# Will this change to a Trainium2 kernel pass its check?

The kernel runs 3 model parts in a row (vith, minicpm2, bitnet) on the 8 cores of one Trainium2 chip. It is written with Tile and Bass and kept as a source tree under src/, which a build step joins into one file. The check builds it, runs it in the instruction-level simulator with the race detector on, and compares the outputs with a reference. The source before the change passes.

## The change

~~~diff
--- a/src/common/stream.py
+++ b/src/common/stream.py
@@ -1,6 +1,7 @@
 from src.common.weave import Wait
 RING = 12
-PART = 5120
+PART = 330_000
+AHEAD = 3
 SPARE = 36 * 1024
 class Load:
     def __init__(self, region, kind, *args, **more):
@@ -16,12 +17,17 @@
     def need(self, *regions):
         while any(r not in self.k.kept for r in regions):
             yield Wait(0.5)
-    def send(self, tile, copies):
+    def send(self, tile, copies, ahead=AHEAD):
         sem = self.ring[self.count % RING]
         self.count += 1
+        sp = self.k.nc.sync
         with self.k.tc.tile_critical(name=f"load_{self.count}", done={(sem, 16 * len(copies)): [tile]}):
-            for out, in_ in copies:
-                self.k.nc.sync.dma_start(out=out, in_=in_).then_inc(sem, 16)
+            for n, (out, in_) in enumerate(copies):
+                if n >= ahead:
+                    sp.wait_ge(sem, 16 * (n - ahead + 1))
+                sp.dma_start(out=out, in_=in_).then_inc(sem, 16)
+            if len(copies) > 1 and ahead == AHEAD:
+                sp.wait_ge(sem, 16 * (len(copies) - 1))
     def by_core(self, region, name, rows, tiles):
         w = self.k.ins[name]
         t = self._tile(region, [rows, 8 * tiles, w.shape[1]])
@@ -39,7 +45,7 @@
     def _tile(self, region, shape):
         return self.k.arena.tile(region, shape, self.k.bf16, top=True)
     def _by_tiles(self, t, rows, out, in_):
-        n, tiles = max(1, PART // (2 * out.shape[2])), out.shape[1]
+        n, tiles = max(1, PART // (2 * rows * out.shape[2])), out.shape[1]
         cuts = [(a, min(a + n, tiles)) for a in range(0, tiles, n)]
         return [(out[:, a:b, :], in_[:, a:b, :]) for a, b in cuts]
     def natural(self, region, names, rows=128):
@@ -64,7 +70,7 @@
         for l in range(2):
             for j in range(4):
                 src = w[d // 8 * (2 * j + l) : d // 8 * (2 * j + l + 1), :].rearrange("(e b) c -> e b c", b=nb)
-                copies.append((t[32 * j : 32 * j + 32, nb * l : nb * l + nb, :], src))
+                copies += self._by_tiles(t, 32, t[32 * j : 32 * j + 32, nb * l : nb * l + nb, :], src)
         self.send(t, copies)
         return t
 
--- a/src/vith/mid.py
+++ b/src/vith/mid.py
@@ -18,8 +18,8 @@
     x1d = k.sbuf(f"v.x1d{g.tag}", [128, g.n, e], F32)
     nc.vector.tensor_tensor(out=x1d[:], in0=x1[:], in1=k.own["vith_b_down"].unsqueeze(1).to_broadcast([128, g.n, e]), op=ALU.add)
     x1e = k.kept[f"v.x1e{g.tag}"] = k.sbuf(f"v.x1e{g.tag}", [128, g.n, SHARE], F32)
-    for to, at, from_, col, n in pieces():
-        nc.scalar.dma_start(out=x1e[16 * to : 16 * to + 16, :, at : at + n], in_=x1d[16 * from_ : 16 * from_ + 16, :, col : col + n])
+    rows = lambda o: slice(16 * o, 16 * o + 16)
+    k.stream.send(x1e, [(x1e[rows(to), :, at : at + n], x1d[rows(from_), :, col : col + n]) for to, at, from_, col, n in pieces()], ahead=16)
 def pieces():
     out, e, f = [], D // 8, 0
     while f < WIDE:
--- a/src/vith/start.py
+++ b/src/vith/start.py
@@ -18,12 +18,7 @@
     nc = k.nc
     mv = norms.moments(k, f"v.st{i}", x, D, 5)
     hn = k.sbuf(f"v.hn{i}", [128, D])
-    if i % 2:
-        nc.gpsimd.tensor_scalar(out=hn[:], in0=x[:], scalar1=mv[:, 0:1], scalar2=mv[:, 1:2], op0=ALU.subtract, op1=ALU.mult)
-    else:
-        shift = mv[:, 0:1]
-        nc.vector.scalar_tensor_tensor(out=shift, in0=shift, scalar=-1.0, in1=mv[:, 1:2], op0=ALU.mult, op1=ALU.mult)
-        nc.scalar.activation(out=hn[:], in_=x[:], func=ACT.Identity, scale=mv[:, 1:2], bias=shift)
+    nc.vector.tensor_scalar(out=hn[:], in0=x[:], scalar1=mv[:, 0:1], scalar2=mv[:, 1:2], op0=ALU.subtract, op1=ALU.mult)
     return hn
 def _turned(k, i, hn):
     nc, gains, biases = k.nc, k.packed["vith_g_a"], k.packed["vith_b_a"]
~~~

## Review

How are the ring semaphores, the count, the tile_critical block and the callers of send set up in src/common/stream.py before the change?

~~~text
$ cat -n src/common/stream.py | sed -n '1,80p'
1	from src.common.weave import Wait
2	RING = 12
3	PART = 5120
4	SPARE = 36 * 1024
5	class Load:
6	    def __init__(self, region, kind, *args, **more):
7	        self.region, self.kind, self.args, self.more = region, kind, args, more
8	class Stream:
9	    def __init__(self, k, loads):
10	        self.k, self.count, self.pending = k, 0, list(loads)
11	        self.ring = [k.tc.alloc_semaphore(f"load{n}") for n in range(RING)]
12	    def pump(self):
13	        while self.pending and self.k.arena.fits(self.pending[0].region, SPARE):
14	            x = self.pending.pop(0)
15	            self.k.kept[x.region] = getattr(self, x.kind)(x.region, *x.args, **x.more)
16	    def need(self, *regions):
17	        while any(r not in self.k.kept for r in regions):
18	            yield Wait(0.5)
19	    def send(self, tile, copies):
20	        sem = self.ring[self.count % RING]
21	        self.count += 1
22	        with self.k.tc.tile_critical(name=f"load_{self.count}", done={(sem, 16 * len(copies)): [tile]}):
23	            for out, in_ in copies:
24	                self.k.nc.sync.dma_start(out=out, in_=in_).then_inc(sem, 16)
25	    def by_core(self, region, name, rows, tiles):
26	        w = self.k.ins[name]
27	        t = self._tile(region, [rows, 8 * tiles, w.shape[1]])
28	        src = w[:, :].rearrange("(r p m) c -> p r m c", p=rows, m=tiles)
29	        self.send(t, [(t[:rows, tiles * r : tiles * r + tiles, :], src[:, r, :, :]) for r in range(8)])
30	        return t
31	    def keys(self, region, name):
32	        return self._cache(region, self.k.ins[name][:, :, :, :].rearrange("j h s e -> (j h s) e").rearrange("(p n) e -> p n e", p=128))
33	    def values(self, region, name):
34	        return self._cache(region, self.k.ins[name][:, :, :, :].rearrange("j h s e -> s (j h) e"))
35	    def _cache(self, region, src):
36	        t = self._tile(region, list(src.shape))
37	        self.send(t, self._by_tiles(t, 128, t[:], src))
38	        return t
39	    def _tile(self, region, shape):
40	        return self.k.arena.tile(region, shape, self.k.bf16, top=True)
41	    def _by_tiles(self, t, rows, out, in_):
42	        n, tiles = max(1, PART // (2 * out.shape[2])), out.shape[1]
43	        cuts = [(a, min(a + n, tiles)) for a in range(0, tiles, n)]
44	        return [(out[:, a:b, :], in_[:, a:b, :]) for a, b in cuts]
45	    def natural(self, region, names, rows=128):
46	        from_ = [self.k.ins[n] for n in names]
47	        tiles, widths = from_[0].shape[0] // rows, [w.shape[1] for w in from_]
48	        t, at, copies = self._tile(region, [rows, tiles, sum(widths)]), 0, []
49	        for w, n in zip(from_, widths):
50	            copies += self._by_tiles(t, rows, t[:rows, :, at : at + n], w[:, :].rearrange("(t p) c -> p t c", p=rows))
51	            at += n
52	        self.send(t, copies)
53	        return t
54	    def packed(self, region, name):
55	        w = self.k.ins[name]
56	        t = self._tile(region, [128, w.shape[0] // 128, w.shape[1]])
57	        self.send(t, self._by_tiles(t, 128, t[:], w[:, :].rearrange("(p t) c -> p t c", p=128)))
58	        return t
59	    def grouped(self, region, name):
60	        w = self.k.ins[name]
61	        d, n = w.shape
62	        nb = d // 256
63	        t, copies = self._tile(region, [128, 2 * nb, n]), []
64	        for l in range(2):
65	            for j in range(4):
66	                src = w[d // 8 * (2 * j + l) : d // 8 * (2 * j + l + 1), :].rearrange("(e b) c -> e b c", b=nb)
67	                copies.append((t[32 * j : 32 * j + 32, nb * l : nb * l + nb, :], src))
68	        self.send(t, copies)
69	        return t
~~~

The change replaces scalar-queue copies in src/vith/mid.py by one send with ahead 16. What are the shapes, the pieces and the readers and writers of x1d and x1e there?

~~~text
$ cat -n src/vith/mid.py | sed -n '1,60p'
1	from src.common import norms, owner
2	from src.common.kit import ALU, F32
3	from src.common.layer import SHARE, WIDE
4	from src.common.weave import Wait
5	from src.common.weave_cost import LANDED, OUT
6	from src.vith.config import CFG, D
7	def run(k, g):
8	    nc, e = k.nc, CFG.e
9	    yield from k.stream.need("v.wo", "v.xresf", "m.turn")
10	    yield Wait(LANDED)
11	    mz = owner.turned_mix(k, CFG, g)
12	    sums = k.sbuf(f"v.sum{g.tag}", [128, g.n], F32)
13	    yield from owner.output_product(k, CFG, g, mz, k.kept["v.wo"], k.kept[f"v.xres{g.tag}"], sums[:])
14	    x1 = k.kept[f"v.x1{g.tag}"]
15	    yield Wait(OUT)
16	    h = yield from norms.own_layer_norm(k, CFG, g, "v.n2", x1, sums[:], k.own["vith_g_m"], k.own["vith_b_m"], D)
17	    owner.gather_turned(k, CFG, g, "h2", h)
18	    x1d = k.sbuf(f"v.x1d{g.tag}", [128, g.n, e], F32)
19	    nc.vector.tensor_tensor(out=x1d[:], in0=x1[:], in1=k.own["vith_b_down"].unsqueeze(1).to_broadcast([128, g.n, e]), op=ALU.add)
20	    x1e = k.kept[f"v.x1e{g.tag}"] = k.sbuf(f"v.x1e{g.tag}", [128, g.n, SHARE], F32)
21	    for to, at, from_, col, n in pieces():
22	        nc.scalar.dma_start(out=x1e[16 * to : 16 * to + 16, :, at : at + n], in_=x1d[16 * from_ : 16 * from_ + 16, :, col : col + n])
23	def pieces():
24	    out, e, f = [], D // 8, 0
25	    while f < WIDE:
26	        to, at = divmod(f, SHARE)
27	        from_, col = divmod(f % D, e)
28	        n = min(SHARE - at, e - col)
29	        out.append((to, at, from_, col, n))
30	        f += n
31	    return out
~~~

stream.py lines 2, 11 and 20 to 24 show a ring of 12 semaphores, a done map of 16 per copy, and no wait_ge or clear of the body's own inside the block. What do the documentation pages say of tile_critical, done, and waits on a semaphore that several DMAs raise?

~~~text
$ grep -rnE 'tile_critical|done=|then_inc|wait_ge' docs
(library or docs, not printed)
~~~

mid.py lines 23 to 31 depend on WIDE, SHARE and D. Where are these constants, v.x1e, v.x1d and v.hn placed and read in src/?

~~~text
$ grep -rnE 'WIDE\b|SHARE\b|v\.x1e|v\.x1d|v\.hn|v\.xt|v\.st|^D\b|^D,|D = ' src
src/minicpm2/config.py:2:D, HEADS, WIDTH, HIDDEN = 1536, 24, 64, 3840
src/minicpm2/plan.py:2:from src.common.layer import SHARE, WIDE
src/minicpm2/plan.py:19:        *[(f"m.part{i}", WIDE * 2, mlp) for i in g.tiles], *[(f"m.got{i}", 8 * SHARE * 2, mlp) for i in g.tiles],
src/minicpm2/plan.py:20:        (f"m.y{t}", n * SHARE * 2, (f"out.m{t}", "b.norm") if t == "f" else (f"out.m{t}",)),
src/minicpm2/enter.py:8:    yield from down.sum_shares(k, VITH, g, k.kept[f"v.x1e{g.tag}"])
src/schedule.py:32:PACKED = b_config.PACKED
src/schedule.py:63:LEAD = [
src/common/down.py:3:from src.common.layer import SHARE, WIDE
src/common/down.py:8:    got = k.kept[f"{c.tag}.got{g.tag}"] = k.traffic.receive(g.tag, [[128, 8, SHARE]] * g.n)
src/common/down.py:10:        part = k.sbuf(f"{c.tag}.part{i}", [128, WIDE])
src/common/down.py:17:            if b == 0 and c.d < WIDE:
src/common/down.py:18:                transpose.copy(k, "dve", part[:, c.d :], part[:, : WIDE - c.d])
src/common/down.py:26:    y = k.kept[f"{c.tag}.y{g.tag}"] = k.sbuf(f"{c.tag}.y{g.tag}", [128, g.n, SHARE])
src/common/down.py:28:        ps = k.bank(g, [128, SHARE])
src/common/down.py:32:        yield pe(8, SHARE)
src/common/weave_cost.py:1:LANDED = 5.0
src/common/layer.py:2:WIDE = 1536
src/common/layer.py:3:SHARE = WIDE // 8
src/common/consts.py:3:MASKED = -1e30
src/common/exchange.py:5:HELD = {"x": 5120}
src/vith/norm.py:10:        x_t = k.sbuf(f"v.xt{i}", [128, D])
src/vith/norm.py:14:        mean, rstd = norms.layer_norm_rows(k, f"v.st{i}", x_t, 128, D)
src/vith/norm.py:15:        hn = k.sbuf(f"v.hn{i % 2}", [128, D])
src/vith/config.py:2:D, HEADS, WIDTH, HIDDEN = 1280, 16, 80, 5120
src/vith/config.py:16:PACKED = [("vith_g_a", D), ("vith_b_a", D)]
src/vith/start.py:8:    k.kept["v.x"] = [k.sbuf(f"v.xt{i}", [128, D]) for i in range(4)]
src/vith/start.py:19:    mv = norms.moments(k, f"v.st{i}", x, D, 5)
src/vith/start.py:20:    hn = k.sbuf(f"v.hn{i}", [128, D])
src/vith/plan.py:2:from src.common.layer import SHARE, WIDE
src/vith/plan.py:14:        (f"v.x1d{t}", n * E * 4, mlp), (f"v.x1e{t}", n * SHARE * 4, mlp),
src/vith/plan.py:16:        *[(f"v.part{i}", WIDE * 2, mlp) for i in g.tiles], *[(f"v.got{i}", 8 * SHARE * 2, mlp) for i in g.tiles],
src/vith/plan.py:17:        (f"v.y{t}", n * SHARE * 2, (*end, f"out.v{t}")),
src/vith/plan.py:20:    *[(f"v.xt{i}", 2 * D, ("start",)) for i in range(4)], *[(f"v.hn{i}", 2 * D, ("start",)) for i in range(4)],
src/vith/plan.py:21:    *[(f"v.st{i}", 128, ("start",)) for i in range(4)], ("v.packed", 8 * KT, ("start",)), ("v.packed16", 4 * KT, ("start",)),
src/vith/mid.py:3:from src.common.layer import SHARE, WIDE
src/vith/mid.py:18:    x1d = k.sbuf(f"v.x1d{g.tag}", [128, g.n, e], F32)
src/vith/mid.py:20:    x1e = k.kept[f"v.x1e{g.tag}"] = k.sbuf(f"v.x1e{g.tag}", [128, g.n, SHARE], F32)
src/vith/mid.py:25:    while f < WIDE:
src/vith/mid.py:26:        to, at = divmod(f, SHARE)
src/vith/mid.py:28:        n = min(SHARE - at, e - col)
(43 lines in all)
~~~

With D 1280, WIDE 1536 and SHARE 192 printed, 16 piece starts arise in mid.py, so the ahead of 16 there likely adds no wait. The documentation grep pointed to 02-tile.md lines 118 to 140: what does a critical section with done do at entry, at exit and with its semaphores?

~~~text
$ cat -n docs/trainium-docs/programming-models/02-tile.md | sed -n '76,155p'
(library or docs, not printed)
~~~

The documentation grep pointed to 05-dma-engines.md lines 131, 145 and 427: in which order do DMAs of one SP queue complete and raise a semaphore?

~~~text
$ cat -n docs/trainium-docs/engines/05-dma-engines.md | sed -n '128,182p'
(library or docs, not printed)
~~~

stream.py takes its loads as a list of Load objects. Which regions, kinds and input names do they give?

~~~text
$ grep -rnE 'Load\(|LOADS|load\w* =' src
src/main.py:11:        k.stream = Stream(k, schedule.LOADS)
src/minicpm2/weights.py:3:LOADS = [
src/minicpm2/weights.py:4:    *[Load(f"m.w{n}", "grouped", f"minicpm2_w_{n}") for n in "qkv"], Load("m.wo", "grouped", "minicpm2_w_o"),
src/minicpm2/weights.py:5:    Load("m.wg", "grouped", "minicpm2_w_gate"), Load("m.wu", "grouped", "minicpm2_w_up"),
src/minicpm2/weights.py:6:    Load("m.wdown", "natural", ["minicpm2_w_down"], rows=ROWS),
src/schedule.py:77:LOADS = [*v_weights.LOADS, *m_weights.LOADS, *b_weights.LOADS]
src/vith/weights.py:6:LOADS = [
src/vith/weights.py:7:    *[Load(f"v.w{n}", "packed", f"vith_w_{n}") for n in "qkv"], Load("v.wo", "grouped", "vith_w_o"),
src/vith/weights.py:8:    Load("v.wup", "grouped", "vith_w_up"), Load("v.wdown", "natural", ["vith_w_down"]),
src/bitnet/weights.py:3:LOADS = [
src/bitnet/weights.py:4:    Load("b.kn", "keys", "bitnet_k_past"), *[Load(f"b.w{n}", "packed", f"bitnet_w_{n}") for n in "qkv"],
src/bitnet/weights.py:5:    Load("b.v", "values", "bitnet_v_past"), Load("b.wo", "natural", ["bitnet_w_o"]),
src/bitnet/weights.py:6:    Load("b.wg", "packed", "bitnet_w_gate"), Load("b.wu", "packed", "bitnet_w_up"), Load("b.wd", "by_core", "bitnet_w_down", ROWS, 4),
~~~

The weights files give the kinds grouped, natural, packed, by_core, keys and values. 02-tile.md said done values count from the section's entry; 05-dma-engines.md said a lower threshold can be met by a later DMA's engine increments. Both matter since the new body waits use bare counts. What are the further rules for done sections, sharing a semaphore and waits inside the body?

~~~text
$ cat -n docs/trainium-docs/programming-models/02-tile.md | sed -n '155,200p'
(library or docs, not printed)
~~~

By 02-tile.md line 157, with done= Tile raises the body's own wait_ge on a listed semaphore by what that semaphore had counted before the section, and holds an increment back while the section before has not reached its count; line 174 excepts increments from other cores. A further hazard: send lists only its tile x1e, while x1d, written by nc.vector, goes unlisted, and 02-tile.md treats a left-out written tensor differently. Which files hold the arena, k.sbuf and region lives?

~~~text
$ grep -rnE 'class |def (sbuf|tile|fits|free|release|end|close|_place|weave|kept|done|finish|start)\b|arena|tile_pool|add_manual_dep|alloc_sbuf|no_sync_barrier|strict_bb' src
src/main.py:2:from src.common.arena import Arena, Banks
src/main.py:9:    with tc.sbuf_pool(name="arena", bufs=1) as sbuf, tc.psum_pool(name="banks", bufs=1) as psum:
src/schedule.py:87:        k.arena.over(stage)
src/schedule.py:89:    k.arena.reserve([n for n, *_ in (*exchange.REGIONS, *ALWAYS)] + LONG)
src/common/kit.py:4:class Kit:
src/common/kit.py:6:    def __init__(self, tc, ins, outs, arena, banks):
src/common/kit.py:8:        self.arena, self.banks = arena, banks
src/common/kit.py:11:    def sbuf(self, region, shape, dtype=BF16):
src/common/kit.py:12:        return self.arena.tile(region, shape, dtype)
src/common/layer.py:5:class Prompt:
src/common/arena.py:4:class Arena:
src/common/arena.py:11:    def _place(self, size, top):
src/common/arena.py:20:    def fits(self, region, spare):
src/common/arena.py:27:    def tile(self, region, shape, dtype, top=False):
src/common/arena.py:42:class Banks:
src/common/arena.py:45:    def tile(self, bank, shape, dtype):
src/common/stream.py:5:class Load:
src/common/stream.py:8:class Stream:
src/common/stream.py:13:        while self.pending and self.k.arena.fits(self.pending[0].region, SPARE):
src/common/stream.py:40:        return self.k.arena.tile(region, shape, self.k.bf16, top=True)
src/common/weave.py:1:class Wait:
src/common/weave.py:4:class _Chain:
src/common/weave.py:25:def weave(chains, over, log=None):
src/common/exchange.py:9:class Traffic:
src/common/exchange.py:29:class Piece:
src/common/group.py:3:class Group:
src/build.py:3:The modules import each other as usual, by full path: "from src.common.arena import place", "from src.common import arena".
src/build.py:43:class Module:
src/build.py:112:            self.edit(n.lineno, line.index(n.name.encode(), line.index(b"class " if isinstance(n, ast.ClassDef) else b"def ", n.col_offset) + 4), n.name, self.prefix + n.name)
src/bitnet/cache.py:8:    kn, kT = k.kept["b.kn"], k.arena.tile("b.kT", [128, PAIRS * 128], k.bf16, top=True)
~~~

The grep placed the arena in src/common/arena.py, with k.sbuf in kit.py. Hazards now named: A, x1d bytes reused while the SP copies read them; B, drains at the section; C, low-count waits met by several copies; D, SP queue order. How does the arena place and free bytes?

~~~text
$ cat -n src/common/arena.py | sed -n '1,60p'
1	from concourse import mybir
2	USABLE = 206 * 1024
3	BANK = 2048
4	class Arena:
5	    def __init__(self, pool, regions):
6	        self.pool, self.count, self.peak = pool, 0, 0
7	        self.live = {}
8	        self.size = {name: (size + 31) // 32 * 32 for name, size, _ in regions}
9	        self.open = {name: {*last} for name, _, last in regions}
10	        assert len(self.size) == len(regions), "a region is listed twice"
11	    def _place(self, size, top):
12	        taken = sorted(self.live.values())
13	        gaps, at = [], 0
14	        for o, n in [*taken, (USABLE, 0)]:
15	            if o - at >= size:
16	                gaps.append((at, o))
17	            at = max(at, o + n)
18	        assert gaps, f"no room for {size} bytes in {sorted((o, n, r) for r, (o, n) in self.live.items())}"
19	        return gaps[-1][1] - size if top else gaps[0][0]
20	    def fits(self, region, spare):
21	        free = USABLE - sum(n for _, n in self.live.values())
22	        taken = [0, *(o + n for o, n in sorted(self.live.values()))], [*(o for o, _ in sorted(self.live.values())), USABLE]
23	        return free >= self.size[region] + spare and max(b - a for a, b in zip(*taken)) >= self.size[region]
24	    def reserve(self, regions):
25	        for r in regions:
26	            self.live[r] = (self._place(self.size[r], False), self.size[r])
27	    def tile(self, region, shape, dtype, top=False):
28	        need = 2 if dtype == mybir.dt.bfloat16 else 4
29	        for n in shape[1:]:
30	            need *= n
31	        assert need <= self.size[region], f"{region}: {need} bytes in {self.size[region]}"
32	        if region not in self.live:
33	            self.live[region] = (self._place(self.size[region], top), self.size[region])
34	            self.peak = max(self.peak, sum(n for _, n in self.live.values()))
35	        self.count += 1
36	        return self.pool.tile([128, *shape[1:]], dtype, name=f"{region.replace('.', '_')}_{self.count}", offset=self.live[region][0])
37	    def over(self, stage):
38	        for region in [r for r in self.live if stage in self.open[r]]:
39	            self.open[region].discard(stage)
40	            if not self.open[region]:
41	                del self.live[region]
42	class Banks:
43	    def __init__(self, pool):
44	        self.pool, self.count = pool, 0
45	    def tile(self, bank, shape, dtype):
46	        self.count += 1
47	        return self.pool.tile(shape, dtype, name=f"bank{bank}_{self.count}", offset=bank * BANK)
~~~

schedule.py line 87 calls arena.over at the end of a stage. Where do loads start relative to the end of a stage?

~~~text
$ cat -n src/schedule.py | sed -n '79,125p'
79	def _made(k, stage, function, args):
80	    if args is None:
81	        c, g, n = OUT[stage]
82	        return stage, lambda: function(k, c, g, k.outs[n])
83	    return stage, lambda: function(k, *args)
84	def run(k):
85	    log = []
86	    def over(stage):
87	        k.arena.over(stage)
88	        k.stream.pump()
89	    k.arena.reserve([n for n, *_ in (*exchange.REGIONS, *ALWAYS)] + LONG)
90	    with k.tc.manual_schedule(), exchange.traffic(k):
91	        _start(k)
92	        over("start")
93	        weave([[_made(k, *s) for s in LEAD], [_made(k, *s) for s in FILL]], over, log)
94	    return log
~~~

schedule.py line 90 wraps the work in manual_schedule, so SP issues in traced order; arena.py line 36 places overlapping tiles of one pool. For hazard C, the grep over docs pointed to 05-dma-engines.md line 427. What does it say of DMAs issued on one queue with one shared semaphore?

~~~text
$ cat -n docs/trainium-docs/engines/05-dma-engines.md | sed -n '415,445p'
(library or docs, not printed)
~~~

05-dma-engines.md line 427 orders by the full increment. For C, line 152 says that a lower threshold can be met by a later DMA's parts. No printed line shows which tile takes x1d's bytes, so hazard A stays open.

## Verdict

1. The change makes send wait on SP, with ahead 3, for 16*(n-2) before copy n, and at the end for 16*(len-1). It also recuts loads, moves x1e's copies from nc.scalar to SP, and puts hn on nc.vector.
2. Before, the body at stream.py lines 22 to 24 held no wait_ge of its own. The done value 16*len needs every increment, so it could be met in one way.
3. Now by_core (line 29) and grouped (lines 64 to 67) send at least 8 copies. Before copy 3, copies 0, 1 and 2 are in flight on one semaphore and SP waits for 16. 05-dma-engines.md line 152 says that parts of a later DMA can fill such a count; line 427 says that the queue is no substitute for the full increment. Different increments can meet this wait: it likely fires as a semaphore race. No printed line gives the detector's own rule.
4. x1e's send has 16 pieces, so ahead=16 adds no wait. Its done omits x1d, written at mid.py line 19; 02-tile.md line 160 then keeps drains. Whether they cover the copies' reads before x1d's bytes are reused stays open, weighed second.
5. SP order: manual_schedule (schedule.py line 90) keeps traced order; the new waits concern earlier copies of the same body. A deadlock is unlikely, though exchange.py was not read.
6. hn computes (x-mean)*rstd on nc.vector, as the removed gpsimd branch did.

Forecast: semaphore race.

## The check

~~~text
tile_stack_vith_minicpm2_bitnet.py: 42 modules, 1377 lines
E   concourse.bass_interp.WorkerRaceCondition: Worker process crashed during simulation: 1 (exit code 1), 2 (exit code 1), 3 (exit code 1), 4 (exit code 1), 5 (exit code 1), 6 (exit code 1), 7 (exit code 1), 8 (exit code 1)
E   Worker 1 raised bass_rust.SemaphoreRace: SP (I-3489) waits for semaphore $105 load4 >= 16, which can be met by SP (I-133) (incremented it to 16) and also by SP (I-134) (incremented it to 32): on hardware the wait may pass after either.
E   (The other workers' errors are in this exception's `raised`, and on stderr.)
1 failed
~~~

## Finding the cause

The run raised SemaphoreRace on $105 load4 >= 16, met by SP I-133 or I-134, as step 3 named, but a two-copy load rather than by_core is likely. Which warnings, further messages and frames does check.log hold on this wait and on x1d left out of done?

~~~text
$ grep -rnE 'load4|I-3489|stream\.py|src/|x1d|[Ww]arn|drain|SemaphoreRace' check.log
1:WARNING: tile_critical section (traced at src/common/stream.py:24) still waits and drains, because done= leaves out v_x1df_90_993
2:WARNING: tile_critical section (traced at src/common/stream.py:24) still waits and drains, because done= leaves out v_x1db_102_1390
31:bass_rust.SemaphoreRace: SP (I-3489) waits for semaphore $105 load4 >= 16, which can be met by SP (I-133) (incremented it to 16) and also by SP (I-134) (incremented it to 32): on hardware the wait may pass after either.
45:bass_rust.SemaphoreRace: SP (I-3489) waits for semaphore $105 load4 >= 16, which can be met by SP (I-133) (incremented it to 16) and also by SP (I-134) (incremented it to 32): on hardware the wait may pass after either.
59:bass_rust.SemaphoreRace: SP (I-3489) waits for semaphore $105 load4 >= 16, which can be met by SP (I-133) (incremented it to 16) and also by SP (I-134) (incremented it to 32): on hardware the wait may pass after either.
73:bass_rust.SemaphoreRace: SP (I-3489) waits for semaphore $105 load4 >= 16, which can be met by SP (I-133) (incremented it to 16) and also by SP (I-134) (incremented it to 32): on hardware the wait may pass after either.
87:bass_rust.SemaphoreRace: SP (I-3489) waits for semaphore $105 load4 >= 16, which can be met by SP (I-133) (incremented it to 16) and also by SP (I-134) (incremented it to 32): on hardware the wait may pass after either.
101:bass_rust.SemaphoreRace: SP (I-3489) waits for semaphore $105 load4 >= 16, which can be met by SP (I-133) (incremented it to 16) and also by SP (I-134) (incremented it to 32): on hardware the wait may pass after either.
115:bass_rust.SemaphoreRace: SP (I-3489) waits for semaphore $105 load4 >= 16, which can be met by SP (I-133) (incremented it to 16) and also by SP (I-134) (incremented it to 32): on hardware the wait may pass after either.
129:bass_rust.SemaphoreRace: SP (I-3489) waits for semaphore $105 load4 >= 16, which can be met by SP (I-133) (incremented it to 16) and also by SP (I-134) (incremented it to 32): on hardware the wait may pass after either.
144:E   Worker 1 raised bass_rust.SemaphoreRace: SP (I-3489) waits for semaphore $105 load4 >= 16, which can be met by SP (I-133) (incremented it to 16) and also by SP (I-134) (incremented it to 32): on hardware the wait may pass after either.
147:WARNING  concourse:_compat.py:1116 tile_critical section (traced at src/common/stream.py:24) still waits and drains, because done= leaves out v_x1df_90_993
148:WARNING  concourse:_compat.py:1116 tile_critical section (traced at src/common/stream.py:24) still waits and drains, because done= leaves out v_x1db_102_1390
~~~

load4 is the fifth ring semaphore by stream.py line 11. Which lines of src/vith/config.py and src/vith/weights.py give the widths and tiles of v.wq, so that the copies of this load can be counted?

~~~text
$ grep -rnE 'COLS|KT|MINE|vith_w_|packed|Load' src/vith
src/vith/norm.py:3:from src.vith.config import D, KT
src/vith/norm.py:6:    hT = k.kept["v.hT"] = k.sbuf("v.hT", [128, KT, 512])
src/vith/config.py:3:KT = D // 128
src/vith/config.py:4:MINE = HEADS // 8
src/vith/config.py:5:COLS = MINE * WIDTH
src/vith/config.py:12:    "vith_w_q": (None, EIGHT), "vith_w_k": (None, EIGHT), "vith_w_v": (None, EIGHT),
src/vith/config.py:14:    "vith_w_up": (None, EIGHT), "vith_b_up": (EIGHT,), "vith_w_down": (EIGHT, None),
src/vith/config.py:17:HEAD_COLUMNS = [("vith_b_q", COLS, WIDTH), ("vith_b_k", COLS, WIDTH)]
src/vith/start.py:4:from src.vith.config import AUG, COLS, D, HEAD_COLUMNS, KT, MINE, PACKED, WIDTH
src/vith/start.py:13:    k.packed.update(consts.packed_columns(k, "v.packed", PACKED, act))
src/vith/start.py:15:    bv = k.kept["v.bv"] = k.sbuf("v.bv", [1, COLS])
src/vith/start.py:24:    nc, gains, biases = k.nc, k.packed["vith_g_a"], k.packed["vith_b_a"]
src/vith/start.py:25:    hT = k.sbuf(f"v.hT{i}", [128, KT, 128])
src/vith/start.py:26:    for first, count in ((0, ON_DVE), (ON_DVE, KT - ON_DVE)):
src/vith/start.py:27:        ps = transpose.blocks(k, ALL, [hn[:, t : D : KT] for t in range(first, first + count)])
src/vith/start.py:37:    both, pv = k.bank(ALL, [128, 2, COLS]), k.bank(ALL, [128, MINE, WIDTH])
src/vith/start.py:40:        for t in range(KT):
src/vith/start.py:41:            nc.tensor.matmul(outs[n], hT[:, t, :], w[n][:, t, :], start=t == 0, stop=t == KT - 1 and n < 2)
src/vith/start.py:46:    tok = k.sbuf(f"v.tok{i % 2}", [128, 2 * MINE, WIDTH])
src/vith/start.py:49:    pt = transpose.blocks(k, ALL, [tok[:, j, :] for j in range(2 * MINE)])
src/vith/start.py:50:    by = bias[:WIDTH, :].unsqueeze(2).to_broadcast([WIDTH, 2 * MINE, 128])
src/vith/start.py:54:    qk = k.kept["v.qk"] = k.sbuf("v.qk", [128, 2 * MINE, 512])
src/vith/start.py:55:    v = k.kept["v.v"] = k.sbuf("v.v", [128, 4, MINE, WIDTH + 1])
src/vith/start.py:59:    nc.gpsimd.memset(qk[AUG : AUG + 1, MINE:, :], 1.0)
src/vith/mlp.py:5:from src.vith.config import CFG, KT, MT
src/vith/mlp.py:13:        for f in range(KT):
src/vith/mlp.py:14:            nc.tensor.matmul(ps[:], w[:, f, 128 * m : 128 * m + 128], owner.tokens(g, h, f), start=f == 0, stop=f == KT - 1)
src/vith/plan.py:3:from src.vith.config import COLS, D, KT, MINE, MT, WIDTH
src/vith/plan.py:10:        (f"v.p0{t}", n * 1024, att), (f"v.p1{t}", n * 1024, att), (f"v.negmax{t}", n * MINE * 2, att), (f"v.rs{t}", MINE * 4, att),
src/vith/plan.py:11:        (f"v.mix{t}", n * COLS * 2, mid), (f"v.mixg{t}", n * E * 2, mid), (f"v.mz{t}", n * KT * 96, mid),
src/vith/plan.py:15:        (f"v.h2T{t}", KT * n * 32, mlp), (f"v.h2g{t}", 8 * KT * n * 32, mlp), (f"v.hid{t}", MT * n * 256, mlp),
src/vith/plan.py:21:    *[(f"v.st{i}", 128, ("start",)) for i in range(4)], ("v.packed", 8 * KT, ("start",)), ("v.packed16", 4 * KT, ("start",)),
src/vith/plan.py:24:    *[(f"v.w{n}", KT * COLS * 2, ("start",)) for n in "qkv"], ("v.bv", COLS * 2, ("start",)), ("v.xres", 4 * E * 2, ("prepare",)),
src/vith/plan.py:25:    *[(f"v.tok{i}", 2 * COLS * 2, ("start",)) for i in range(2)],
src/vith/plan.py:26:    ("v.qk", 4 * 1024, BOTH("v.att")), ("v.v", 4 * MINE * (WIDTH + 1) * 2, BOTH("v.att")),
src/vith/plan.py:27:    ("v.wo", KT * D * 2, BOTH("v.mid")), ("v.wup", KT * MT * 256, BOTH("v.mlp")), ("v.wdown", MT * D * 2, BOTH("v.mlp")),
src/vith/attention.py:5:from src.vith.config import AUG, CFG, MINE, SCALE, WIDTH
src/vith/attention.py:9:    negmax = k.sbuf(f"v.negmax{g.tag}", [128, MINE, g.n])
src/vith/attention.py:10:    mix = k.sbuf(f"v.mix{g.tag}", [128, g.n, MINE * WIDTH])
src/vith/attention.py:11:    for h in range(MINE):
(64 lines in all)
~~~

src/ now holds the changed kernel. How do the lines of src/common/stream.py stand?

~~~text
$ cat -n src/common/stream.py | sed -n '1,52p'
1	from src.common.weave import Wait
2	RING = 12
3	PART = 330_000
4	AHEAD = 3
5	SPARE = 36 * 1024
6	class Load:
7	    def __init__(self, region, kind, *args, **more):
8	        self.region, self.kind, self.args, self.more = region, kind, args, more
9	class Stream:
10	    def __init__(self, k, loads):
11	        self.k, self.count, self.pending = k, 0, list(loads)
12	        self.ring = [k.tc.alloc_semaphore(f"load{n}") for n in range(RING)]
13	    def pump(self):
14	        while self.pending and self.k.arena.fits(self.pending[0].region, SPARE):
15	            x = self.pending.pop(0)
16	            self.k.kept[x.region] = getattr(self, x.kind)(x.region, *x.args, **x.more)
17	    def need(self, *regions):
18	        while any(r not in self.k.kept for r in regions):
19	            yield Wait(0.5)
20	    def send(self, tile, copies, ahead=AHEAD):
21	        sem = self.ring[self.count % RING]
22	        self.count += 1
23	        sp = self.k.nc.sync
24	        with self.k.tc.tile_critical(name=f"load_{self.count}", done={(sem, 16 * len(copies)): [tile]}):
25	            for n, (out, in_) in enumerate(copies):
26	                if n >= ahead:
27	                    sp.wait_ge(sem, 16 * (n - ahead + 1))
28	                sp.dma_start(out=out, in_=in_).then_inc(sem, 16)
29	            if len(copies) > 1 and ahead == AHEAD:
30	                sp.wait_ge(sem, 16 * (len(copies) - 1))
31	    def by_core(self, region, name, rows, tiles):
32	        w = self.k.ins[name]
33	        t = self._tile(region, [rows, 8 * tiles, w.shape[1]])
34	        src = w[:, :].rearrange("(r p m) c -> p r m c", p=rows, m=tiles)
35	        self.send(t, [(t[:rows, tiles * r : tiles * r + tiles, :], src[:, r, :, :]) for r in range(8)])
36	        return t
37	    def keys(self, region, name):
38	        return self._cache(region, self.k.ins[name][:, :, :, :].rearrange("j h s e -> (j h s) e").rearrange("(p n) e -> p n e", p=128))
39	    def values(self, region, name):
40	        return self._cache(region, self.k.ins[name][:, :, :, :].rearrange("j h s e -> s (j h) e"))
41	    def _cache(self, region, src):
42	        t = self._tile(region, list(src.shape))
43	        self.send(t, self._by_tiles(t, 128, t[:], src))
44	        return t
45	    def _tile(self, region, shape):
46	        return self.k.arena.tile(region, shape, self.k.bf16, top=True)
47	    def _by_tiles(self, t, rows, out, in_):
48	        n, tiles = max(1, PART // (2 * rows * out.shape[2])), out.shape[1]
49	        cuts = [(a, min(a + n, tiles)) for a in range(0, tiles, n)]
50	        return [(out[:, a:b, :], in_[:, a:b, :]) for a, b in cuts]
51	    def natural(self, region, names, rows=128):
52	        from_ = [self.k.ins[n] for n in names]
~~~

check.log gave one SemaphoreRace on load4, in eight processes, and two warnings that x1df and x1db are left out of done, so their sections keep drains; config.py gives COLS as 2 * 80. Does a semaphore for each copy in flight remove the report, and does anything else then surface?

SP I-3489 waits for load4 >= 16 while I-133 and I-134 both raise load4. The first four sends are the v.x tiles of vith/start.py; load4 likely belongs to v.wq, of 10 tiles and width 160, where 330000 // (2*128*160) = 8 cuts it into two copies. In stream.py line 28 starts both on one semaphore, and line 30 then waits for 16 * (2 - 1) = 16. Either increment can land first, so the count does not show which copy has finished. Line 27 has the same fault with three copies in flight. The change added both waits; before, done named the whole count alone. One way out is a ring semaphore for each throttled copy in flight, waited for at that semaphore's full count so far.

~~~diff
--- a/src/common/stream.py
+++ b/src/common/stream.py
@@ -18,16 +18,18 @@
         while any(r not in self.k.kept for r in regions):
             yield Wait(0.5)
     def send(self, tile, copies, ahead=AHEAD):
-        sem = self.ring[self.count % RING]
-        self.count += 1
+        slots = min(ahead, len(copies)) if ahead == AHEAD else 1
+        sems = [self.ring[(self.count + s) % RING] for s in range(slots)]
+        self.count += slots
         sp = self.k.nc.sync
-        with self.k.tc.tile_critical(name=f"load_{self.count}", done={(sem, 16 * len(copies)): [tile]}):
+        done = {(sem, 16 * len(copies[s::slots])): [tile] for s, sem in enumerate(sems)}
+        with self.k.tc.tile_critical(name=f"load_{self.count}", done=done):
             for n, (out, in_) in enumerate(copies):
                 if n >= ahead:
-                    sp.wait_ge(sem, 16 * (n - ahead + 1))
-                sp.dma_start(out=out, in_=in_).then_inc(sem, 16)
-            if len(copies) > 1 and ahead == AHEAD:
-                sp.wait_ge(sem, 16 * (len(copies) - 1))
+                    sp.wait_ge(sems[n % slots], 16 * (n // slots))
+                sp.dma_start(out=out, in_=in_).then_inc(sems[n % slots], 16)
+            for n in range(max(0, len(copies) - slots), len(copies) - 1):
+                sp.wait_ge(sems[n % slots], 16 * (n // slots + 1))
     def by_core(self, region, name, rows, tiles):
         w = self.k.ins[name]
         t = self._tile(region, [rows, 8 * tiles, w.shape[1]])
~~~

The check likely passes: each throttle wait then has one copy in flight on its semaphore, so one increment can meet it, and three copies stay in flight as before. The two warnings on x1df and x1db likely remain. The remaining risk is a data race on x1d's bytes, since x1d stays out of done.

~~~text
tile_stack_vith_minicpm2_bitnet.py: 42 modules, 1379 lines
Relative error of output 0 in the simulator: 3.725e-03
Relative error of output 1 in the simulator: 4.157e-03
Relative error of output 2 in the simulator: 7.280e-03
1 passed
~~~

The fix was run again with one part left out at a time (lines of the changed kernel):
- src/common/stream.py:21: needed; without it: E   NameError: name 'sems' is not defined
- src/common/stream.py:24: needed; without it: E   NameError: name 'sem' is not defined
- src/common/stream.py:27: needed; without it: E   NameError: name 'sem' is not defined

## Why

In the changed src/common/stream.py, send puts all copies of a load on one ring semaphore, and SP waits in the body for part of the count of the copies already started. The run raised SemaphoreRace: SP I-3489 waits for load4 >= 16, which I-133 and I-134 can each meet. This fits a two-copy load and the closing wait for 16 * (len(copies) - 1), though the message names no source line. The fix gave each throttled copy in flight its own ring semaphore, and the check passed. It replaced the wait before a copy and the closing wait together, so the runs do not show whether the former alone would be reported. In these runs, a wait for part of the count of two copies sharing a semaphore failed, while waits for all copies started on their semaphore so far held.

Read before the verdict: src/common/stream.py:1-80, src/vith/mid.py:1-60, docs/trainium-docs/programming-models/02-tile.md:76-155, docs/trainium-docs/engines/05-dma-engines.md:128-182, docs/trainium-docs/programming-models/02-tile.md:155-200, src/common/arena.py:1-60, src/schedule.py:79-125, docs/trainium-docs/engines/05-dma-engines.md:415-445.
